# Will this change to a Trainium2 kernel pass its check?

The kernel runs 3 model parts in a row (switch, bloom560, glmedge) on the 8 cores of one Trainium2 chip. It is written with Tile and Bass and kept as a source tree under src/, which a build step joins into one file. The check builds it, runs it in the instruction-level simulator with the race detector on, and compares the outputs with a reference. The source before the change passes.

## The change

~~~diff
--- a/src/bloom560/attention.py
+++ b/src/bloom560/attention.py
@@ -16,7 +16,7 @@
     def score(self, u):
         if u % 8 == 0:
             self.wait_for(u // 8, Q, K)
-        if u == 8:
+        if u == 9:
             self.wait_for(1, TURNED)
         super().score(u)
     def turn(self, u, *only):
@@ -38,16 +38,21 @@
 def attention(k, biases):
     k.dve.wait(k.nc.scalar, biases)
     k.dve.wait(k.nc.vector, biases)
-    one, two = Projection(k, 0, (1, 0, 5, 7)), Projection(k, 1, (1, 3, 3, 1))
+    one, two = Projection(k, 0, (1, 0, 5, 7)), Projection(k, 1, (1, 3, 3, 3))
     first, second = range(3), range(3, 6)
     one.project(K)
+    one.take(K)
     one.project(Q)
+    one.take(Q)
     one.project(V, first)
     Attention(k, (one, two)).run({
-        (1, "score"): lambda: one.project(V, second), (2, "score"): lambda: two.project(K, first),
-        (2, "turn"): one.turn, (2, "mix"): lambda: two.project(K, second),
-        (3, "mix"): lambda: two.project(Q, first, one.ticks[Q]), (4, "turn"): lambda: two.project(Q, second),
-        (5, "turn"): lambda: two.project(V, first, two.ticks[K]), (6, "turn"): lambda: two.project(V, second),
-        (7, "turn"): two.turn,
+        (1, "score"): lambda: (one.project(V, second), one.take(V)),
+        (2, "score"): lambda: two.project(K, first), (2, "turn"): one.turn,
+        (3, "score"): lambda: (two.project(K, second), two.take(K)),
+        (3, "mix"): lambda: two.project(Q, first, one.ticks[Q]),
+        (4, "turn"): lambda: two.project(Q, second), (5, "score"): lambda: two.take(Q),
+        (5, "turn"): lambda: two.project(V, first, two.ticks[K]),
+        (6, "turn"): lambda: two.project(V, second), (7, "score"): lambda: two.take(V),
+        (8, "score"): two.turn,
     })
 
--- a/src/bloom560/qkv.py
+++ b/src/bloom560/qkv.py
@@ -4,28 +4,29 @@
 Q, K, V, TURNED = range(4)
 class Projection:
     def __init__(self, k, c, banks):
-        self.k, self.c, self.banks, self.ticks = k, c, banks, {}
+        self.k, self.c, self.banks, self.ticks, self.projected = k, c, banks, {}, {}
         self.z = (k.a.zall2_1 if c else k.a.zall2_0)[:]
     def project(self, m, steps=range(KIN), free=()):
-        k, a, c, nc, v, s = self.k, self.k.a, self.c, self.k.nc, self.k.nc.vector, self.k.nc.scalar
+        a, nc = self.k.a, self.k.nc
         for counter, tick in free:
             counter.wait(nc.tensor, tick)
-        cols, bank, head_a, head_b = slice(512 * c, 512 * c + 512), a.bank(self.banks[m]), slice(0, 64), slice(64, 128)
-        z = self.z.rearrange("p r k (b j) -> p k b r j", b=2)
+        bank, z = a.bank(self.banks[m]), self.z.rearrange("p r k (b j) -> p k b r j", b=2)
         for t in steps:
             last = nc.tensor.matmul(bank.rearrange("p (b r j) -> p b r j", b=2, r=8), a.wqkv2[:, t, m, :], z[:, t, :, :, :], start=t == 0, stop=t == KIN - 1)
-        if steps[-1] < KIN - 1:
-            return
-        tick = k.pe(last)
+        if steps[-1] == KIN - 1:
+            self.projected[m] = self.k.pe(last)
+    def take(self, m):
+        k, a, c, v, s = self.k, self.k.a, self.c, self.k.nc.vector, self.k.nc.scalar
+        cols, bank, head_a, head_b = slice(512 * c, 512 * c + 512), a.bank(self.banks[m]), slice(0, 64), slice(64, 128)
         if m == V:
-            k.pe.wait(s, tick)
+            k.pe.wait(s, self.projected[V])
             self.ticks[V] = [(k.act, k.act(s.activation(a.vt2[:, cols], bank, ACTF.Identity, bias=a.bias2[:, 2:3])))]
             return
-        k.pe.wait(v, tick)
+        k.pe.wait(v, self.projected[m])
         if m == K:
             self.ticks[K] = [(k.dve, k.dve(v.tensor_scalar(a.k2[:, cols], bank, a.bias2[:, 1:2], None, op0=ALU.add)))]
             return
-        k.pe.wait(s, k.pe.n)
+        k.pe.wait(s, self.projected[Q])
         one = k.act(s.activation(a.qa2[head_a, cols], bank[head_a, :], ACTF.Identity, bias=a.bias2[head_a, 3:4], scale=0.125))
         two = k.dve(v.tensor_scalar(a.qb2[head_b, cols], bank[head_b, :], a.bias2[head_b, 0:1], 0.125, op0=ALU.add, op1=ALU.mult))
         self.ticks[Q] = [(k.act, one), (k.dve, two)]
--- a/src/common/softmax.py
+++ b/src/common/softmax.py
@@ -134,7 +134,7 @@
         self.mix(n - 2)
         self.normalize(n - 4, 3)
         self.mix(n - 1)
-        warm(self.k, 1, 2)
+        warm(self.k, 1, 1)
         self.send(n - 4, 3, on_act=True)
         self.normalize(n - 1, 1)
         self.send(n - 1, 1)
--- a/src/switch/front.py
+++ b/src/switch/front.py
@@ -3,12 +3,11 @@
 from src.common.norm import mean_square
 from src.switch.config import D, EPS, KT
 TURNED = (0, 4, 5)
-def load_x(k, half):
-    x, got = k.ins["switch_x"][512 * half : 512 * half + 512, :].rearrange("(p i) f -> p i f", i=4), {}
-    for i in (0, 2):
-        ticket = k.stream.load(k.a.x1all, k.a.x1all[:, 4 * half + i : 4 * half + i + 2, :], x[:, i : i + 2, :])
-        got |= {4 * half + i: ticket, 4 * half + i + 1: ticket}
-    return got
+def load_x(k, j):
+    half, i = j // 2, 2 * (j % 2)
+    x = k.ins["switch_x"][512 * half : 512 * half + 512, :].rearrange("(p i) f -> p i f", i=4)
+    ticket = k.stream.load(k.a.x1all, k.a.x1all[:, 2 * j : 2 * j + 2, :], x[:, i : i + 2, :])
+    return {2 * j: ticket, 2 * j + 1: ticket}
 class Tokens:
     def __init__(self, k, got):
         self.k, self.got, self.ticks = k, got, {}
--- a/src/switch/sections.py
+++ b/src/switch/sections.py
@@ -20,10 +20,11 @@
         first = constants.begin(k)
         k.pool.wait(nc.tensor, first)
         warm(k, 3, 10)
-        got_x = front.load_x(k, 0)
+        got_x = front.load_x(k, 0) | front.load_x(k, 1)
         got_c = columns.direct(k, a.ga1, "switch_g_a", 6)
+        got_x |= front.load_x(k, 2)
         got_w = qkv.load_w(k, (qkv.K,))
-        got_x |= front.load_x(k, 1)
+        got_x |= front.load_x(k, 3)
         got_w |= qkv.load_w(k, (qkv.Q, qkv.V))
         x = front.Tokens(k, got_x)
         sides = constants.sides(k, first)
~~~

## Review

The diff splits Projection.project into project and take, and moves bank index three and several calls in src/bloom560/attention.py. The first question is which waits and schedule the old file holds around these hunks, and how score, turn and mix use the ticks.

~~~text
$ cat -n src/bloom560/attention.py | sed -n '1,60p'
1	from src.bloom560.qkv import K, Q, TURNED, V, Projection
2	from src.common.softmax import Units, spread
3	class Attention(Units):
4	    order = [(0, range(0, 4)), (1, range(0, 4)), (0, range(4, 8)), (1, range(7, 3, -1))]
5	    units = [(h, i, 128 * i + 128) for h, tiles in order for i in tiles]
6	    on_dve = (1, 3, 5, 7, 9, 11, 13)
7	    def __init__(self, k, projections):
8	        super().__init__(k)
9	        a, self.projections = k.a, projections
10	        self.key, self.v = a.k2, a.v2
11	        self.s, self.p, self.pt, self.nat, self.negm, self.rec, self.back = a.s2, a.p2, a.pt2, a.nat2, a.negm2, a.rec2, a.ident
12	    def wait_for(self, c, *what):
13	        for m in what:
14	            for counter, tick in self.projections[c].ticks[m]:
15	                counter.wait(self.k.nc.tensor, tick)
16	    def score(self, u):
17	        if u % 8 == 0:
18	            self.wait_for(u // 8, Q, K)
19	        if u == 8:
20	            self.wait_for(1, TURNED)
21	        super().score(u)
22	    def turn(self, u, *only):
23	        if u == 1:
24	            self.wait_for(0, V)
25	        super().turn(u, *only)
26	    def mix(self, u):
27	        if u % 8 == 0:
28	            self.wait_for(u // 8, TURNED)
29	        super().mix(u)
30	    def q(self, head, tile):
31	        return (self.k.a.qb2 if head else self.k.a.qa2)[:, 128 * tile : 128 * tile + 128]
32	    def bias(self, head, tile, n):
33	        return self.k.a.alibi2[:, head, 1024 - n : 1024]
34	    def weights(self, p, j):
35	        return p[:, 128 * j : 128 * j + 128]
36	    def sent(self, g, i, n, turned, on_act):
37	        return spread(self.k.a.mix2[64 * (g % 2) : 64 * (g % 2) + 64, :, 64 * (g // 2) : 64 * (g // 2) + 64], i, n, turned)
38	def attention(k, biases):
39	    k.dve.wait(k.nc.scalar, biases)
40	    k.dve.wait(k.nc.vector, biases)
41	    one, two = Projection(k, 0, (1, 0, 5, 7)), Projection(k, 1, (1, 3, 3, 1))
42	    first, second = range(3), range(3, 6)
43	    one.project(K)
44	    one.project(Q)
45	    one.project(V, first)
46	    Attention(k, (one, two)).run({
47	        (1, "score"): lambda: one.project(V, second), (2, "score"): lambda: two.project(K, first),
48	        (2, "turn"): one.turn, (2, "mix"): lambda: two.project(K, second),
49	        (3, "mix"): lambda: two.project(Q, first, one.ticks[Q]), (4, "turn"): lambda: two.project(Q, second),
50	        (5, "turn"): lambda: two.project(V, first, two.ticks[K]), (6, "turn"): lambda: two.project(V, second),
51	        (7, "turn"): two.turn,
52	    })
~~~

The old file waits for TURNED of the second projection at score 8 and mix 8; the diff moves the first to 9 and changes bank 1 to 3. From the import of Units at line 2: which banks do score, turn and mix in src/common/softmax.py use?

~~~text
$ cat -n src/common/softmax.py | sed -n '1,78p'
1	from src.common.arena import BF
2	from src.common.kernel import ACTF, ALU
3	from src.common.warm import warm
4	COLUMNS = (slice(0, 65), slice(65, 130))
5	def spread(half, i, n, turned):
6	    if n == 4:
7	        return [(half.rearrange("p s (b j) -> p b s j", b=2), turned.rearrange("p (b s j) -> p b s j", b=2, s=8))]
8	    pairs, at = [], 0
9	    while n:
10	        m, b, s = 2 - i % 2 if n > 1 else 1, i // 2, 4 * (i % 2)
11	        pairs.append((half[:, s : s + 4 * m, 32 * b : 32 * b + 32], turned[:, at : at + 128 * m].rearrange("p (s j) -> p s j", j=32)))
12	        i, n, at = i + m, n - m, at + 128 * m
13	    return pairs
14	class Units:
15	    key = v = s = p = pt = nat = negm = rec = back = None
16	    units = on_dve = ()
17	    def __init__(self, k):
18	        self.k, self.t, self.last = k, {}, len(self.units) - 1
19	    def wait(self, engine, *key):
20	        counter, tick = self.t[key]
21	        counter.wait(engine, tick)
22	    def mixed(self, u):
23	        return (6 + u // 4 % 2 if u < self.last else 7 - u // 4 % 2), self.units[u][1] % 4
24	    def halves(self, u):
25	        n = self.units[u][2] // 128
26	        mid = (n + 1) // 2 if u == self.last else n
27	        return [(i, lo, hi, bank) for i, lo, hi, bank in ((0, 0, mid, 4 + u % 2), (1, mid, n, 0)) if lo < hi]
28	    def score(self, u):
29	        k, nc, (head, tile, n) = self.k, self.k.nc, self.units[u]
30	        if u >= 2:
31	            self.wait(nc.tensor, "max", u - 2)
32	        out = k.a.bank(2 * (u % 2), 2)
33	        for x in range(0, n, 512):
34	            last = nc.tensor.matmul(out[:, x : min(n, x + 512)], self.q(head, tile), self.key[:, x : min(n, x + 512)], start=True, stop=True)
35	        self.t["score", u] = k.pe, k.pe(last)
36	    def maximum(self, u):
37	        k, v, (head, tile, n) = self.k, self.k.nc.vector, self.units[u]
38	        self.wait(v, "score", u)
39	        if u >= 2:
40	            self.wait(v, "exp", u - 2, 0)
41	        self.t["max", u] = k.dve, k.dve(v.tensor_tensor_reduce(
42	            out=self.s[:, u % 2, 0:n], in0=k.a.bank(2 * (u % 2), 2)[:, 0:n], in1=self.bias(head, tile, n), scale=-1.0, scalar=3.0e38,
43	            op0=ALU.add, op1=ALU.min, accum_out=self.negm[:, u : u + 1],
44	        ))
45	    def exp(self, u):
46	        k, s = self.k, self.k.nc.scalar
47	        self.wait(s, "max", u)
48	        if u >= 2:
49	            self.wait(s, "turn", u - 2, 0)
50	        for i, lo, hi, _ in self.halves(u):
51	            x = slice(128 * lo, 128 * hi)
52	            self.t["exp", u, i] = k.act, k.act(s.activation(self.p[:, u % 2, x], self.s[:, u % 2, x], ACTF.Exp, bias=self.negm[:, u : u + 1], scale=-1.0))
53	    def turn(self, u, only=slice(None)):
54	        k, nc = self.k, self.k.nc
55	        for i, lo, hi, bank in self.halves(u)[only]:
56	            self.wait(nc.tensor, "exp", u, i)
57	            if u >= 2:
58	                self.wait(nc.tensor, *(("max", u - 1) if i else ("copy", u - 2, 0)))
59	            for j in range(lo, hi):
60	                last = nc.tensor.transpose(k.a.bank(bank, dtype=BF)[:, 128 * (j - lo) : 128 * (j - lo) + 128], self.weights(self.p[:, u % 2, :], j), k.a.ident[:])
61	            self.t["turn", u, i] = k.pe, k.pe(last)
62	    def copy(self, u):
63	        k, nc = self.k, self.k.nc
64	        on_dve = u in self.on_dve or u == self.last
65	        eng, c, copy = (nc.vector, k.dve, nc.vector.tensor_copy) if on_dve else (nc.scalar, k.act, nc.scalar.copy)
66	        for i, lo, hi, bank in self.halves(u):
67	            self.wait(eng, "turn", u, i)
68	            if u >= 2 and not i:
69	                self.wait(eng, "mix", u - 2)
70	            self.t["copy", u, i] = c, c(copy(self.pt[:, u % 2, 128 * lo : 128 * hi], k.a.bank(bank, dtype=BF)[:, 0 : 128 * (hi - lo)]))
71	    def mix(self, u):
72	        k, nc, (bank, place), taken = self.k, self.k.nc, self.mixed(u), COLUMNS[self.units[u][0]]
73	        if u % 4 == 0 and u >= 8:
74	            self.wait(nc.tensor, "sent", u - 8)
75	        if u == self.last:
76	            self.wait(nc.tensor, "sent", u - 7)
77	        out, v, n = k.a.bank(bank)[:, 128 * place : 128 * place + 65], self.v[:].rearrange("p j h e -> p j (h e)"), self.units[u][2] // 128
78	        for i, lo, hi, _ in self.halves(u):
~~~

The attention file hands its callbacks to run of Units, and the diff edits warm near line 137 of src/common/softmax.py. What order does the second half of that file, including run and its tail, give to score, turn, mix, normalize, send and the callbacks?

~~~text
$ cat -n src/common/softmax.py | sed -n '79,145p'
79	            self.wait(nc.tensor, "copy", u, i)
80	            for j in range(lo, hi):
81	                last = nc.tensor.matmul(out, self.pt[:, u % 2, 128 * j : 128 * j + 128], v[:, j, taken], start=j == 0, stop=j == n - 1)
82	        self.t["mix", u] = k.pe, k.pe(last)
83	    def places(self, first, n):
84	        lo = min(self.mixed(u)[1] for u in range(first, first + n))
85	        return slice(lo, lo + n)
86	    def normalize(self, first, n):
87	        k, v, at = self.k, self.k.nc.vector, self.places(first, n)
88	        out = k.a.bank(self.mixed(first)[0]).rearrange("p (u e) -> p u e", u=4)[:, at, :]
89	        self.wait(v, "mix", first + n - 1)
90	        k.dve.wait(v, k.dve(v.reciprocal(self.rec[:, at], out[:, :, 64])))
91	        self.t["nat", first] = k.dve, k.dve(v.tensor_tensor(self.nat[:, at, :], out[:, :, 0:64], self.rec[:, at].unsqueeze(2).broadcast_to([128, n, 64]), op=ALU.mult))
92	    def send(self, first, n, on_act=False):
93	        k, nc, at, head = self.k, self.k.nc, self.places(first, n), self.units[first][0]
94	        self.wait(nc.tensor, "nat", first)
95	        turned = k.a.bank(self.mixed(first)[0], dtype=BF)[0:64, 0:512]
96	        for u in range(at.start, at.stop):
97	            last = nc.tensor.transpose(turned[:, 128 * u : 128 * u + 128], self.nat[:, u, :], self.back[:])
98	        eng, c = (nc.scalar, k.act) if on_act else (nc.vector, k.dve)
99	        k.pe.wait(eng, k.pe(last))
100	        for out, in_ in self.sent(first // 4, at.start, n, turned[:, 128 * at.start : 128 * at.stop], on_act):
101	            last = self.deliver(eng, head, out, in_, on_act)
102	        self.t["sent", first] = c, c(last)
103	    def deliver(self, eng, head, out, in_, on_act):
104	        return eng.copy(out, in_) if on_act else eng.tensor_copy(out, in_)
105	    def run(self, beside):
106	        n = self.last + 1
107	        for step in range(n):
108	            at = lambda place: beside[step, place]() if (step, place) in beside else None
109	            self.score(step)
110	            self.maximum(step)
111	            if step >= 1:
112	                self.exp(step - 1)
113	            at("score")
114	            if step >= 2:
115	                self.turn(step - 2)
116	                self.copy(step - 2)
117	            at("turn")
118	            if step >= 3:
119	                self.mix(step - 3)
120	            at("mix")
121	            if step % 4 == 3 and step >= 7:
122	                self.normalize(step - 7, 4)
123	            if step % 4 == 0 and step >= 8:
124	                self.send(step - 8, 4)
125	        self.exp(n - 1)
126	        self.turn(n - 2)
127	        self.copy(n - 2)
128	        self.turn(n - 1, slice(0, 1))
129	        self.mix(n - 3)
130	        self.turn(n - 1, slice(1, 2))
131	        self.copy(n - 1)
132	        warm(self.k, 1, 1)
133	        self.send(n - 8, 4)
134	        self.mix(n - 2)
135	        self.normalize(n - 4, 3)
136	        self.mix(n - 1)
137	        warm(self.k, 1, 2)
138	        self.send(n - 4, 3, on_act=True)
139	        self.normalize(n - 1, 1)
140	        self.send(n - 1, 1)
141	        warm(self.k, 1, 5)
~~~

Those lines showed the order: scores alternate bank pairs 0-1 and 2-3, use the upper bank only when n exceeds 512, which starts at unit 8. Hazards: bank 3 shared by K, V, TURNED and score 9; the tick waits; the load order. From the qkv hunk: how do project and turn in src/bloom560/qkv.py guard these?

~~~text
$ cat -n src/bloom560/qkv.py | sed -n '1,60p'
1	from src.bloom560.config import KIN
2	from src.common.arena import BF
3	from src.common.kernel import ACTF, ALU
4	Q, K, V, TURNED = range(4)
5	class Projection:
6	    def __init__(self, k, c, banks):
7	        self.k, self.c, self.banks, self.ticks = k, c, banks, {}
8	        self.z = (k.a.zall2_1 if c else k.a.zall2_0)[:]
9	    def project(self, m, steps=range(KIN), free=()):
10	        k, a, c, nc, v, s = self.k, self.k.a, self.c, self.k.nc, self.k.nc.vector, self.k.nc.scalar
11	        for counter, tick in free:
12	            counter.wait(nc.tensor, tick)
13	        cols, bank, head_a, head_b = slice(512 * c, 512 * c + 512), a.bank(self.banks[m]), slice(0, 64), slice(64, 128)
14	        z = self.z.rearrange("p r k (b j) -> p k b r j", b=2)
15	        for t in steps:
16	            last = nc.tensor.matmul(bank.rearrange("p (b r j) -> p b r j", b=2, r=8), a.wqkv2[:, t, m, :], z[:, t, :, :, :], start=t == 0, stop=t == KIN - 1)
17	        if steps[-1] < KIN - 1:
18	            return
19	        tick = k.pe(last)
20	        if m == V:
21	            k.pe.wait(s, tick)
22	            self.ticks[V] = [(k.act, k.act(s.activation(a.vt2[:, cols], bank, ACTF.Identity, bias=a.bias2[:, 2:3])))]
23	            return
24	        k.pe.wait(v, tick)
25	        if m == K:
26	            self.ticks[K] = [(k.dve, k.dve(v.tensor_scalar(a.k2[:, cols], bank, a.bias2[:, 1:2], None, op0=ALU.add)))]
27	            return
28	        k.pe.wait(s, k.pe.n)
29	        one = k.act(s.activation(a.qa2[head_a, cols], bank[head_a, :], ACTF.Identity, bias=a.bias2[head_a, 3:4], scale=0.125))
30	        two = k.dve(v.tensor_scalar(a.qb2[head_b, cols], bank[head_b, :], a.bias2[head_b, 0:1], 0.125, op0=ALU.add, op1=ALU.mult))
31	        self.ticks[Q] = [(k.act, one), (k.dve, two)]
32	    def turn(self):
33	        k, a, c, nc = self.k, self.k.a, self.c, self.k.nc
34	        for counter, tick in self.ticks[V]:
35	            counter.wait(nc.tensor, tick)
36	        vt = a.bank(self.banks[TURNED], dtype=BF)[:, 0:512]
37	        for i in range(4):
38	            last = nc.tensor.transpose(vt[:, 128 * i : 128 * i + 128], a.vt2[:, 512 * c + 128 * i : 512 * c + 128 * i + 128], a.ident[:])
39	        k.pe.wait(nc.scalar, k.pe(last))
40	        out = a.v2[:, 4 * c : 4 * c + 4, :, 0:64]
41	        self.ticks[TURNED] = [(k.act, k.act(nc.scalar.copy(out, vt.rearrange("p (i h e) -> p i h e", i=4, h=2))))]
~~~

The softmax lines placed warm in the tail at lines 132, 137 and 141 without showing its body, and the diff turns load_x into a call per j. Over the whole of src/, where are warm, load_x, Projection, the stream object and Stream defined and used?

~~~text
$ grep -rnE 'def warm|warm\(|load_x|Projection\(|k\.stream|class Stream|stream =|x1all|got_x' src
src/bloom560/sections.py:33:        warm(k, 3, 10)
src/bloom560/sections.py:54:        warm(k, 2, 4)
src/bloom560/sections.py:68:        warm(k, 3, 10)
src/bloom560/front.py:7:    warm(k, 4, 8)
src/bloom560/outproj.py:24:    warm(k, 3, 8)
src/bloom560/attention.py:41:    one, two = Projection(k, 0, (1, 0, 5, 7)), Projection(k, 1, (1, 3, 3, 1))
src/bloom560/load.py:4:    st, a, ins = k.stream, k.a, k.ins
src/bloom560/load.py:15:    st, a, ins = k.stream, k.a, k.ins
src/bloom560/load.py:24:        k.stream.load(k.a.wo2, k.a.wo2[:, i : i + 4, :], w[:, i : i + 4, :])
src/bloom560/load.py:29:        k.stream.load(tile, tile[:], w[:, c, :])
src/bloom560/load.py:33:    return {c: k.stream.load(tile, tile[:], w[c, :, :, :]) for c, tile in tiles.items()}
src/bloom560/load.py:36:        k.stream.load(k.a.brow2, k.a.brow2[0:1, i, :], k.ins[f"bloom560_{name}"][:].unsqueeze(0))
src/switch/sections.py:13:        pe="ps ident zeros x1all h1t w_raw qa1 qb1 k1 p1 pt1 v1 nat1 flip",
src/switch/sections.py:14:        act="ps x1all junk_s r1 ga1f h1t qf1 k1 v1 s1 negm1 p1 pt1 mix1",
src/switch/sections.py:15:        dve="ps ga1 ga1f x1all junk_v r1 h1t side sides k1 qf1 qa1 qb1 bias_a bias_b s1 negm1 pt1 rec1 nat1 mix1",
src/switch/sections.py:22:        warm(k, 3, 10)
src/switch/sections.py:23:        got_x = front.load_x(k, 0)
src/switch/sections.py:26:        got_x |= front.load_x(k, 1)
src/switch/sections.py:28:        x = front.Tokens(k, got_x)
src/switch/sections.py:124:        warm(k, 5, 2)
src/switch/sections.py:131:        warm(k, 5, 3)
src/switch/route.py:7:    g, st, a = k.ins["switch_gates"], k.stream, k.a
src/switch/route.py:16:    warm(k, 6, 9)
src/switch/front.py:6:def load_x(k, half):
src/switch/front.py:9:        ticket = k.stream.load(k.a.x1all, k.a.x1all[:, 4 * half + i : 4 * half + i + 2, :], x[:, i : i + 2, :])
src/switch/front.py:24:        self.ticks["square", i] = c, c(mean_square(nc, eng, junk[:], a.x1all[:, i, :], D, a.r1[:, i : i + 1]))
src/switch/front.py:33:        x, v = self.k.a.x1all[:, i, :], self.k.nc.vector
src/switch/front.py:45:                last = nc.tensor.transpose(a.bank(TURNED[c // 2], dtype=BF)[:, at : at + 128], a.x1all[:, i, c::KT], a.ident[:])
src/switch/plan.py:11:    **stack(A0, ("x1all", [8, 768], BF), ("h1t", [6, 1024], BF)),
src/switch/outproj.py:28:    warm(k, 6, 6)
src/switch/outproj.py:40:    warm(k, 6, 9)
src/switch/load.py:5:    st, a, pb = k.stream, k.a, k.ins["switch_pos_bias"]
src/switch/load.py:14:            k.stream.load(wo1, wo1[rows, h::2, :], w[head, :, :, :])
src/switch/load.py:16:    k.stream.load(k.a.xo, k.a.xo[:], src(k.ins["switch_x"], k.pid_sp * (32 * D), (256 * D, 4), (D, 32), (1, D)))
src/switch/load.py:22:    return [k.stream.load(tile, tile[:, n * i : n * i + n, :], w[:, n * i : n * i + n, :]) for i in range(3)]
src/switch/qkv.py:12:    return {m: k.stream.load(a.w_raw, a.w_raw[:, m, :, :], ins[f"switch_w_{'qkv'[m]}"][:, :].rearrange("(p k) c -> p k c", p=128)) for m in names}
src/common/warm.py:2:def warm(k, bank, n):
src/common/stream.py:2:class Stream:
src/common/stream.py:23:    k.stream.load(getattr(k.a, name), k.a.first_column(name)[0:1, :], k.ins["bloom560_b_o"][0:1].unsqueeze(0))
src/common/order.py:23:    k.stream.reset()
(53 lines in all)
~~~

The turn lines 34-41 wait for V before writing the TURNED bank and publish an act tick after reading it; warm's body is still unseen. The grep located the Stream class in src/common/stream.py. How does load there pick queues, semaphores and tickets, so that a changed load order matters?

~~~text
$ cat -n src/common/stream.py | sed -n '1,30p'
1	RING = 16
2	class Stream:
3	    def __init__(self, tc):
4	        self.queue = tc.nc.sync
5	        self.ring = [tc.alloc_semaphore(f"load{i}") for i in range(RING)]
6	        self.next, self.counts, self.done = 0, [0] * RING, {}
7	    def reset(self):
8	        self.counts, self.done = [0] * RING, {}
9	    def load(self, tensor, out, in_):
10	        i = self.next
11	        self.next = (i + 1) % RING
12	        sem = self.ring[i]
13	        if self.counts[i]:
14	            self.queue.wait_ge(sem, self.counts[i])
15	        self.queue.dma_start(out=out, in_=in_).then_inc(sem, 16)
16	        self.counts[i] += 16
17	        self.done.setdefault((sem, self.counts[i]), []).append(tensor[:])
18	        return sem, self.counts[i]
19	def landed(engine, *tickets):
20	    for sem, count in tickets:
21	        engine.wait_ge(sem, count)
22	def rest(k, name):
23	    k.stream.load(getattr(k.a, name), k.a.first_column(name)[0:1, :], k.ins["bloom560_b_o"][0:1].unsqueeze(0))
~~~

The grep showed load_x called at lines 23 and 26 of src/switch/sections.py. In which order do that file's sections issue loads, pass tickets and declare tile users around the changed hunk?

~~~text
$ cat -n src/switch/sections.py | sed -n '1,60p'
1	from src.bloom560 import load as bloom_load
2	from src.bloom560 import prepare
3	from src.common import columns, constants
4	from src.common.norm import LN_EXP
5	from src.common.order import finished, section
6	from src.common.stream import landed, rest
7	from src.common.warm import touch, warm
8	from src.switch import attention, experts, front, load, outproj, qkv, route
9	def attend(k):
10	    nc, a = k.nc, k.a
11	    with section(
12	        k, "switch_attention",
13	        pe="ps ident zeros x1all h1t w_raw qa1 qb1 k1 p1 pt1 v1 nat1 flip",
14	        act="ps x1all junk_s r1 ga1f h1t qf1 k1 v1 s1 negm1 p1 pt1 mix1",
15	        dve="ps ga1 ga1f x1all junk_v r1 h1t side sides k1 qf1 qa1 qb1 bias_a bias_b s1 negm1 pt1 rec1 nat1 mix1",
16	        pool=constants.ALL + " gx2 bx2 wext2 v1 mix1",
17	    ):
18	        nc.scalar.preload_act_table_set(LN_EXP)
19	        k.find_half()
20	        first = constants.begin(k)
21	        k.pool.wait(nc.tensor, first)
22	        warm(k, 3, 10)
23	        got_x = front.load_x(k, 0)
24	        got_c = columns.direct(k, a.ga1, "switch_g_a", 6)
25	        got_w = qkv.load_w(k, (qkv.K,))
26	        got_x |= front.load_x(k, 1)
27	        got_w |= qkv.load_w(k, (qkv.Q, qkv.V))
28	        x = front.Tokens(k, got_x)
29	        sides = constants.sides(k, first)
30	        for i in range(4):
31	            x.square(i)
32	            if i % 2:
33	                x.rstd(i // 2)
34	        nc.vector.wait_ge(*got_c)
35	        gain = k.dve(nc.vector.tensor_copy(a.ga1f[:], a.ga1[:]))
36	        k.dve.wait(nc.scalar, gain)
37	        for i in range(4):
38	            x.scale(i)
39	            if i % 2:
40	                x.turn(i // 2)
41	        k.find_index()
42	        got_b = load.load_bias(k)
43	        load.load_out_projection(k)
44	        load.load_own_tokens(k)
45	        route.load_gates(k)
46	        columns.direct(k, a.gm1, "switch_g_m", 6)
47	        load.load_expert(k, "gate")
48	        load.load_expert(k, "up")
49	        x.square(4)
50	        k.dve.wait(nc.vector, gain)
51	        x.out(0, 1)
52	        x.square(5)
53	        x.rstd(2)
54	        x.out(0, 0)
55	        x.out(0, 2)
56	        landed(nc.tensor, got_w[qkv.K])
57	        first_k = qkv.project(k, qkv.K, 0, x)
58	        landed(nc.tensor, got_w[qkv.Q])
59	        first_q = qkv.project(k, qkv.Q, 0, x)
60	        x.square(6)
~~~

Stream.load rotates sixteen semaphores on one queue and, for a slot already used since the last reset, waits for its earlier load before reuse; sections.py lines 23-27 issue x, column and weight loads in that ring order. How do the tickets of got_x reach readers of x1all in src/switch/front.py after the diff's renumbering?

~~~text
$ cat -n src/switch/front.py | sed -n '1,52p'
1	from src.common.arena import BF
2	from src.common.kernel import ACTF
3	from src.common.norm import mean_square
4	from src.switch.config import D, EPS, KT
5	TURNED = (0, 4, 5)
6	def load_x(k, half):
7	    x, got = k.ins["switch_x"][512 * half : 512 * half + 512, :].rearrange("(p i) f -> p i f", i=4), {}
8	    for i in (0, 2):
9	        ticket = k.stream.load(k.a.x1all, k.a.x1all[:, 4 * half + i : 4 * half + i + 2, :], x[:, i : i + 2, :])
10	        got |= {4 * half + i: ticket, 4 * half + i + 1: ticket}
11	    return got
12	class Tokens:
13	    def __init__(self, k, got):
14	        self.k, self.got, self.ticks = k, got, {}
15	    def wait(self, engine, *key):
16	        counter, tick = self.ticks[key]
17	        counter.wait(engine, tick)
18	    def square(self, i):
19	        nc, a = self.k.nc, self.k.a
20	        eng, c, junk = (nc.scalar, self.k.act, a.junk_s) if i % 2 else (nc.vector, self.k.dve, a.junk_v)
21	        eng.wait_ge(*self.got[i])
22	        if i >= 2:
23	            self.wait(eng, "square", i - 2)
24	        self.ticks["square", i] = c, c(mean_square(nc, eng, junk[:], a.x1all[:, i, :], D, a.r1[:, i : i + 1]))
25	    def rstd(self, j):
26	        a, s, act = self.k.a, self.k.nc.scalar, self.k.act
27	        r = a.r1[:, 2 * j : 2 * j + 2]
28	        for i in (2 * j, 2 * j + 1):
29	            self.wait(s, "square", i)
30	        act.wait(s, act(s.activation(r, r, ACTF.Ln, bias=EPS)))
31	        self.ticks["rstd", j] = act, act(s.activation(r, r, ACTF.Exp, scale=-0.5))
32	    def scale(self, i):
33	        x, v = self.k.a.x1all[:, i, :], self.k.nc.vector
34	        self.wait(v, "rstd", i // 2)
35	        self.ticks["scale", i] = self.k.dve, self.k.dve(v.tensor_scalar_mul(x, x, self.k.a.r1[:, i : i + 1]))
36	    def turn(self, j):
37	        a, nc, n = self.k.a, self.k.nc, j // 2
38	        for i in (2 * j, 2 * j + 1):
39	            self.wait(nc.tensor, "scale", i)
40	        for c in range(KT):
41	            if j == 2:
42	                self.wait(nc.tensor, "out", 0, c | 1)
43	            for i in (2 * j, 2 * j + 1):
44	                at = 512 * (c % 2) + 128 * (i % 4)
45	                last = nc.tensor.transpose(a.bank(TURNED[c // 2], dtype=BF)[:, at : at + 128], a.x1all[:, i, c::KT], a.ident[:])
46	            if j % 2 and c % 2:
47	                self.ticks["turned", n, c // 2] = self.k.pe, self.k.pe(last)
48	    def out(self, n, b):
49	        a, nc = self.k.a, self.k.nc
50	        eng, counter = (nc.scalar, self.k.act) if b == 1 else (nc.vector, self.k.dve)
51	        self.wait(eng, "turned", n, b)
52	        for c in (2 * b, 2 * b + 1):
~~~

The grep placed a call of k.stream.reset at line 23 of src/common/order.py, beside the section helper that sections.py imports. What becomes of the ring semaphores' counts there, and what orders them with loads, waits and tile releases?

~~~text
$ cat -n src/common/order.py | sed -n '1,70p'
1	from contextlib import contextmanager
2	class Counter:
3	    def __init__(self, tc, name, engine):
4	        self.sem, self.engine, self.n = tc.alloc_semaphore(name), engine, 0
5	        self.seen = {}
6	    def __call__(self, ins, by=1):
7	        ins.then_inc(self.sem, by)
8	        self.n += by
9	        return self.n
10	    def wait(self, engine, tick):
11	        if tick > self.seen.get(engine, 0):
12	            engine.wait_ge(self.sem, tick)
13	            self.seen[engine] = tick
14	    def reset(self):
15	        self.n, self.seen = 0, {}
16	def finished(k, counter, *names):
17	    k.early.setdefault((counter.sem, counter.n), []).extend(getattr(k.a, x)[:] for x in names)
18	@contextmanager
19	def section(k, name, **uses):
20	    counters = dict(pe=k.pe, act=k.act, dve=k.dve, pool=k.pool)
21	    for c in counters.values():
22	        c.reset()
23	    k.stream.reset()
24	    k.early, done = {}, {}
25	    with k.tc.tile_critical(name=name, done=done):
26	        yield
27	        for which, names in uses.items():
28	            c = counters[which]
29	            assert c.n, (name, which)
30	            done.setdefault((c.sem, c.n), []).extend(getattr(k.a, x)[:] for x in names.split())
31	        for key, tensors in (*k.early.items(), *k.stream.done.items()):
32	            done.setdefault(key, []).extend(tensors)
~~~

The uses of warm in the tail were found earlier, but not its body; the Counter class whose wait and call the projected ticks use stands at lines 2-15 of src/common/order.py. Over src/common, how are warm, the counter's wait and its increment written?

~~~text
$ grep -rnE 'def |class |self\.n\b|wait_ge|then_inc|seen|matmul|alloc_semaphore|clear|start=|range\(n\)' src/common
src/common/norm.py:3:def rstd(nc, out, var, eps):
src/common/norm.py:6:def mean_square(nc, engine, junk, x, n, out):
src/common/norm.py:12:def ln_stats(nc, stats, mv, chunks, eps):
src/common/warm.py:2:def warm(k, bank, n):
src/common/warm.py:4:    for _ in range(n):
src/common/warm.py:5:        k.nc.tensor.matmul(out, k.a.zeros[:, 0:128], k.a.zeros[:], start=True, stop=True)
src/common/warm.py:6:def touch(k, pe="", act="", dve="", bank=7, spare=6):
src/common/warm.py:9:        nc.tensor.matmul(k.a.bank(bank)[0:1, 0:1], column(name), k.a.zeros[:, 0:1], start=True, stop=True)
src/common/arena.py:9:def nbytes(free, dtype):
src/common/arena.py:14:class Arena:
src/common/arena.py:15:    def __init__(self, tc, *plans):
src/common/arena.py:26:    def first_column(self, name):
src/common/arena.py:31:    def bank(self, b, n=1, dtype=F32):
src/common/arena.py:34:def stack(base, *items, end=BYTES):
src/common/stream.py:2:class Stream:
src/common/stream.py:3:    def __init__(self, tc):
src/common/stream.py:5:        self.ring = [tc.alloc_semaphore(f"load{i}") for i in range(RING)]
src/common/stream.py:7:    def reset(self):
src/common/stream.py:9:    def load(self, tensor, out, in_):
src/common/stream.py:14:            self.queue.wait_ge(sem, self.counts[i])
src/common/stream.py:15:        self.queue.dma_start(out=out, in_=in_).then_inc(sem, 16)
src/common/stream.py:19:def landed(engine, *tickets):
src/common/stream.py:21:        engine.wait_ge(sem, count)
src/common/stream.py:22:def rest(k, name):
src/common/order.py:2:class Counter:
src/common/order.py:3:    def __init__(self, tc, name, engine):
src/common/order.py:4:        self.sem, self.engine, self.n = tc.alloc_semaphore(name), engine, 0
src/common/order.py:5:        self.seen = {}
src/common/order.py:6:    def __call__(self, ins, by=1):
src/common/order.py:7:        ins.then_inc(self.sem, by)
src/common/order.py:8:        self.n += by
src/common/order.py:9:        return self.n
src/common/order.py:10:    def wait(self, engine, tick):
src/common/order.py:11:        if tick > self.seen.get(engine, 0):
src/common/order.py:12:            engine.wait_ge(self.sem, tick)
src/common/order.py:13:            self.seen[engine] = tick
src/common/order.py:14:    def reset(self):
src/common/order.py:15:        self.n, self.seen = 0, {}
src/common/order.py:16:def finished(k, counter, *names):
src/common/order.py:19:def section(k, name, **uses):
(85 lines in all)
~~~

Tickets follow ring slots with the same x1all rows, and section releases tiles at final counts plus early ones from finished and the stream's tickets; warm publishes no tick there. The diff moves the vt2 turn past normalize at step 7. Where are vt2, v2, nat2, zall2 and wqkv2 placed, and what calls finished?

~~~text
$ grep -rnE 'vt2|nat2|zall2|wqkv2|finished\(|attention\(|KIN =|stack\(' src/bloom560
src/bloom560/sections.py:21:        finished(k, k.dve, "z2t")
src/bloom560/sections.py:25:        pe="ps ident vrows wraw2 ba2 wext2 bx2 wqkv2 zall2_0 zall2_1 vt2 qa2 qb2 k2 p2 pt2 v2 nat2 zeros",
src/bloom560/sections.py:26:        act="ps zeros bias2 qa2 vt2 v2 s2 negm2 p2 pt2 mix2",
src/bloom560/sections.py:27:        dve="ps cols bias2 qa2 qb2 k2 v2 alibi2 negm2 s2 pt2 rec2 nat2 mix2",
src/bloom560/sections.py:31:        touch(k, pe="wqkv2", act="qa2 vt2 v2 p2", dve="k2 qb2 s2 mix2")
src/bloom560/sections.py:40:        attention.attention(k, biases)
src/bloom560/sections.py:60:        finished(k, k.dve, "own3")
src/bloom560/sections.py:62:        finished(k, k.pe, *(f"wu2_{i}" for i in range(8)))
src/bloom560/sections.py:70:        finished(k, k.dve, *"ps st2 mv2 shift2 z3 h3t gm2f bm2f junk3 r3 strip3 w3g z4".split())
src/bloom560/plan.py:5:    **stack(WO2, ("wo2", [8, 1024], BF)),
src/bloom560/plan.py:6:    **stack(WQ2, ("wraw2", [3, 6, 128], BF), ("wqkv2", [6, 3, 128], BF), end=A0),
src/bloom560/plan.py:7:    **stack(WU2 + 16_384, ("wext2", [3, 6, 128], BF), end=WU2 + 21_504),
src/bloom560/plan.py:8:    **stack(W0 + 40_960, ("s2", [2, 1024], F32), ("p2", [2, 1024], BF), ("pt2", [2, 1024], BF), end=W0 + 57_344),
src/bloom560/plan.py:9:    **stack(W0 + 57_344, ("alibi2", [2, 1024], F32), end=WU2),
src/bloom560/plan.py:10:    **stack(
src/bloom560/plan.py:13:        ("vt2", [1024], BF), ("v2", [8, 2, 65], BF), ("nat2", [4, 64], BF), end=A0 + 22_016,
src/bloom560/plan.py:15:    **stack(A0 + 22_016, ("zall2_0", [8, 6, 64], BF), ("zall2_1", [8, 6, 64], BF), ("mix2", [8, 128], BF), ("got2", [8, 128], BF)),
src/bloom560/plan.py:16:    **stack(A0 + 22_016, ("hid2", [32, 128], BF), ("h3t", [8, 128], BF), ("z3", [1024], BF)),
src/bloom560/plan.py:17:    **stack(A0 + 38_944, ("y1b", [1024], BF), ("brow2", [2, 1024], BF), end=A0 + 45_088),
src/bloom560/plan.py:18:    **stack(
src/bloom560/attention.py:11:        self.s, self.p, self.pt, self.nat, self.negm, self.rec, self.back = a.s2, a.p2, a.pt2, a.nat2, a.negm2, a.rec2, a.ident
src/bloom560/attention.py:38:def attention(k, biases):
src/bloom560/prepare.py:38:            out = a.wqkv2[0:43, t - 1, :, :]
src/bloom560/prepare.py:41:            scaled = act(s.activation(a.wqkv2[:, t, :, :], a.wraw2[:, :, t, :], ACTF.Copy, scale=a.ga2f[:, t : t + 1]))
src/bloom560/qkv.py:8:        self.z = (k.a.zall2_1 if c else k.a.zall2_0)[:]
src/bloom560/qkv.py:16:            last = nc.tensor.matmul(bank.rearrange("p (b r j) -> p b r j", b=2, r=8), a.wqkv2[:, t, m, :], z[:, t, :, :, :], start=t == 0, stop=t == KIN - 1)
src/bloom560/qkv.py:22:            self.ticks[V] = [(k.act, k.act(s.activation(a.vt2[:, cols], bank, ACTF.Identity, bias=a.bias2[:, 2:3])))]
src/bloom560/qkv.py:38:            last = nc.tensor.transpose(vt[:, 128 * i : 128 * i + 128], a.vt2[:, 512 * c + 128 * i : 512 * c + 128 * i + 128], a.ident[:])
~~~

The plan lists vt2, v2 and nat2 consecutively in one stack call; finished has no call between lines 25 and 40. Open: which code issues on the sync queue, how direct loads, what KIN is, and what arena.bank returns?

~~~text
$ grep -rnE 'def direct|nc\.sync|self\.queue|stream\.load|st\.load|KIN\b.*=|KT\b.*=|self\.psum|self\.ps\b|getitem|return .*\[.*b \*|got_c' src
src/bloom560/config.py:2:KT, KIN, FT = D // 128, DIN // 128, F // 128
src/bloom560/sections.py:36:        k.dve.wait(k.nc.sync, biases)
src/bloom560/sections.py:56:        k.pe.wait(nc.sync, ticks[-1])
src/bloom560/sections.py:63:        k.pe.wait(nc.sync, k.pe.n)
src/bloom560/load.py:5:    k.pool.wait(k.nc.sync, zeros)
src/bloom560/load.py:8:        st.load(a.wraw2, a.wraw2[:, i, :, :], w[0:768, :].rearrange("(p k) c -> p k c", p=128))
src/bloom560/load.py:9:        st.load(a.wext2, a.wext2[0:42, i, :, :], w[768:1020, :].rearrange("(p k) c -> p k c", p=42))
src/bloom560/load.py:10:        st.load(a.wext2, a.wext2[42:43, i, 0:4, :], w[1020:1024, :].rearrange("(p k) c -> p k c", p=1))
src/bloom560/load.py:13:        st.load(ext, ext[42:43, 0:4], ins[name][1020:1024].rearrange("(p k) -> p k", p=1))
src/bloom560/load.py:20:    st.load(a.slope2, a.slope2[:], src(ins["bloom560_slope"], 0, (0, 128), (1, 2)))
src/bloom560/load.py:24:        k.stream.load(k.a.wo2, k.a.wo2[:, i : i + 4, :], w[:, i : i + 4, :])
src/bloom560/load.py:29:        k.stream.load(tile, tile[:], w[:, c, :])
src/bloom560/load.py:33:    return {c: k.stream.load(tile, tile[:], w[c, :, :, :]) for c, tile in tiles.items()}
src/bloom560/load.py:36:        k.stream.load(k.a.brow2, k.a.brow2[0:1, i, :], k.ins[f"bloom560_{name}"][:].unsqueeze(0))
src/bloom560/qkv.py:9:    def project(self, m, steps=range(KIN), free=()):
src/switch/config.py:2:KT = D // 128
src/switch/fallback.py:20:        nc.sync.dma_start(out=a.fw[:, 0, :, :], in_=gate[:, :, cols])
src/switch/fallback.py:21:        nc.sync.dma_start(out=a.fw[:, 1, :, :], in_=up[:, :, cols])
src/switch/fallback.py:22:        nc.sync.dma_start(out=a.fd[:], in_=down[:, m, :])
src/switch/sections.py:24:        got_c = columns.direct(k, a.ga1, "switch_g_a", 6)
src/switch/sections.py:34:        nc.vector.wait_ge(*got_c)
src/switch/route.py:9:        st.load(a.gall, a.gall[32 * b : 32 * b + 32, :, :], src(g, 2048 * b, (8, 32), (256, 8), (1, 8)))
src/switch/route.py:10:    st.load(a.gown, a.gown[:], src(g, k.pid_sp * 256, (2048, 4), (8, 32), (1, 8)))
src/switch/front.py:9:        ticket = k.stream.load(k.a.x1all, k.a.x1all[:, 4 * half + i : 4 * half + i + 2, :], x[:, i : i + 2, :])
src/switch/attention.py:55:    def __getitem__(self, key):
src/switch/load.py:7:        st.load(a.bias_a, a.bias_a[:], src(pb, k.half_sp * (2 * 2047), (1, 128), (1, 1920))),
src/switch/load.py:8:        st.load(a.bias_b, a.bias_b[:], src(pb, 2047 + 512 - k.half_sp * 512, (1, 128), (1, 1408))),
src/switch/load.py:14:            k.stream.load(wo1, wo1[rows, h::2, :], w[head, :, :, :])
src/switch/load.py:16:    k.stream.load(k.a.xo, k.a.xo[:], src(k.ins["switch_x"], k.pid_sp * (32 * D), (256 * D, 4), (D, 32), (1, D)))
src/switch/load.py:22:    return [k.stream.load(tile, tile[:, n * i : n * i + n, :], w[:, n * i : n * i + n, :]) for i in range(3)]
src/switch/qkv.py:12:    return {m: k.stream.load(a.w_raw, a.w_raw[:, m, :, :], ins[f"switch_w_{'qkv'[m]}"][:, :].rearrange("(p k) c -> p k c", p=128)) for m in names}
src/common/arena.py:25:        self.ps = nc.alloc_psum_tensor("ps", [128, 4096], F32)
src/common/arena.py:32:        view = self.ps[:, 512 * b : 512 * (b + n)]
src/common/stream.py:4:        self.queue = tc.nc.sync
src/common/stream.py:14:            self.queue.wait_ge(sem, self.counts[i])
src/common/stream.py:15:        self.queue.dma_start(out=out, in_=in_).then_inc(sem, 16)
src/common/stream.py:23:    k.stream.load(getattr(k.a, name), k.a.first_column(name)[0:1, :], k.ins["bloom560_b_o"][0:1].unsqueeze(0))
src/common/columns.py:7:def direct(k, tile, name, n, first=0, rows=128):
src/common/columns.py:9:    return k.stream.load(tile, tile[0:rows, 0:n], vec[first : first + rows * n].rearrange("(p c) -> p c", c=n))
src/common/columns.py:12:    return [k.stream.load(rows, rows[AT[name] : AT[name] + n, :], k.ins[name][:].rearrange("(c p) -> c p", p=128)) for name, n in TURNED]
(50 lines in all)
~~~

The last grep showed Stream on nc.sync, direct as one stream load, bank b as 512 columns of one psum tensor, and KIN as DIN // 128 without its number; the plan's six wqkv2 blocks make six likely. What does the check report for the changed kernel?

## Verdict

1. The change splits project into matmuls and take, takes PSUM later, moves TURNED of the second projection from bank 1 to bank 3, turns it after score 8, shortens one warm and issues an x load before the K weights.
2. Bank 3 weighs most. It holds K, then V, then TURNED, then score 9. V's first matmul waits for ticks[K], set at step 3. turn waits for ticks[V] (qkv.py 34-35), whose activation reads bank 3. Score 9 now waits for TURNED, whose copy reads it. Scores 3, 5 and 7 have n at most 512 and stay in bank 2.
3. Bank 1 holds Q. Score 8, the first with n above 512, waits for both Q ticks (attention.py 17-18). TURNED no longer lies there, so its wait may move to 9.
4. Ticks: each take follows its full project, and each ticks lookup follows its take. Counter.wait uses rising counts, so a stored tick is safe.
5. Cycles: at step 8 PE waits for V's activation, queued on ACT at step 7 behind exp(6); its matmuls were issued in two halves, at steps 5 and 6. No cycle appears. mix 8 runs at step 11, after the turn.
6. vt2, v2 and nat2 are stacked consecutively (plan.py 13).
7. Loads: load_x covers the same rows and ticket keys; ring slots swap, but each reuse within a section waits for its earlier load (stream.py 13-14).
8. warm publishes no tick; the remaining waits stand. The value of KIN was not printed, likely six.

Forecast: passes.

## The check

~~~text
tile_stack_switch_bloom560_glmedge.py: 40 modules, 1714 lines
Relative error of output 0 in the simulator: 4.140e-03
Relative error of output 1 in the simulator: 6.874e-03
Relative error of output 2 in the simulator: 7.981e-03
1 passed
~~~

## What the pass rests on

The check passed with relative errors of 4.140e-03, 6.874e-03 and 7.981e-03, which does not show which guard matters. The choice falls on the wait at score 9, the reader-before-writer order of bank 3. Does removing that wait alone fail the check?

The wait at u == 9 orders score 9 after the ACT copy in Projection.turn. That copy reads 512 BF columns of bank 3, the bytes of its first 256 F32 columns. Score 9 has n = 768 and writes columns 512 to 767 of bank(2, 2), the same bytes. Its other wait, on max 7, concerns DVE, and the PE waits read for step 8 do not follow that copy. Without it the matmul should race with the copy.

~~~diff
--- a/src/bloom560/attention.py
+++ b/src/bloom560/attention.py
@@ -16,8 +16,6 @@
     def score(self, u):
         if u % 8 == 0:
             self.wait_for(u // 8, Q, K)
-        if u == 9:
-            self.wait_for(1, TURNED)
         super().score(u)
     def turn(self, u, *only):
         if u == 1:
~~~

Data race: the race detector likely reports a RaceCondition on the psum tensor ps between the score 9 matmul in src/common/softmax.py line 34 and the ACT copy at the end of Projection.turn in src/bloom560/qkv.py.

~~~text
tile_stack_switch_bloom560_glmedge.py: 40 modules, 1712 lines
E   concourse.bass_interp.WorkerRaceCondition: Worker process crashed during simulation: 1 (exit code 1), 2 (exit code 1), 3 (exit code 1), 4 (exit code 1), 5 (exit code 1), 6 (exit code 1), 7 (exit code 1), 8 (exit code 1)
E   Worker 1 raised bass_rust.PsumBankConflict: PSUM bank conflict (core 0): PE WRITE(ps) and the earlier Activation READ(ps) both use PSUM bank 3, partitions 0-31, and nothing orders them: the earlier instruction is Activation instruction #110 and engine PE is only synchronized with Activation instructions through #108. Two engines may not access one 2048-byte PSUM bank within the same 32-partition quadrant at the same time, reads included and whether or not their bytes overlap (here partitions 0-127 on Activation and 0-127 on PE): the bank is one single-ported RAM per partition and the hardware does not arbitrate. On trn2 the NEFF runs to completion and NRT reports TRAINIUM_NC_ERROR_TYPE_PSUM_COLLISION (NRT_EXEC_COMPLETED_WITH_ERR, code 1004), a colliding read can return corrupted data and a colliding Activation or DVE write is mostly dropped; measured for every pairing of a PE write, an Activation read or write and a DVE read or write in one block, clean across quadrants and across banks. Order the two with a semaphore wait, or put them on different banks. (neuron-cc's scheduler f
E   Prior Instruction I-2257 : ACT TensorCopy wait:S[pe]>=122 out=[dt.bfloat16@timed_kernel/v2_207_set+520:[[1040, 128], [65, 8], [1, 64]]] in=[dt.bfloat16@ps_set+3072:[[8192, 128], [1, 512]]]  update:S[act]++1 layer=timed_kernel
E   Current Instruction I-2274 :  PE Matmult out=[dt.float32@ps_set+1536:[[4096, 128], [1, 256]]] in=[dt.bfloat16@timed_kernel/k2_205_set+512:[[1024, 128], [1, 256]], dt.bfloat16@timed_kernel/qa2_203_set+640:[[1024, 128], [1, 128]]] start_tensor_calc=True stop_tensor_calc=True tile_size=(128, 128) tile_position=(0, 0)  update:S[pe]++1 layer=timed_kernel
E   Prior READ AP: PhysicalAccessPattern(ap=[[8192, 128], [1, 512]], offset=3072, dtype=dt.bfloat16, dynamic_ap_info=None, memref='ps', memsetref='ps_set', shape_register=None, bass_ap=None)
E   Current WRITE AP: PhysicalAccessPattern(ap=[[4096, 128], [1, 256]], offset=1536, dtype=dt.float32, dynamic_ap_info=None, memref='ps', memsetref='ps_set', shape_register=None, bass_ap=None)
E   Prior Instruction Traceback:
E     File "test_sim_stack_switch_bloom560_glmedge.py", line 1161, in test_tile_stack_switch_bloom560_glmedge
E       _rtest()
E     File "test_sim_stack_switch_bloom560_glmedge.py", line 867, in test_tile_stack_switch_bloom560_glmedge
E       _ret = tile_stack_switch_bloom560_glmedge_kernel(tc, ins, outs)
E     File "src/main.py:29, in tile_stack_switch_bloom560_glmedge_kernel
E       schedule__run(k)
E     File "src/schedule.py:22, in schedule__run
E       bloom560_sections__attend(k)
E     File "src/bloom560/sections.py:40, in bloom560_sections__attend
E       bloom560_attention__attention(k, biases)
E     File "src/bloom560/attention.py:46, in bloom560_attention__attention
E       bloom560_attention__Attention(k, (one, two)).run({
E     File "src/common/softmax.py:113, in run
E       at("score")
E     File "src/common/softmax.py:108, in <lambda>
E       at = lambda place: beside[step, place]() if (step, place) in beside else None
E     File "src/bloom560/qkv.py:42, in turn
E       self.ticks[bloom560_qkv__TURNED] = [(k.act, k.act(nc.scalar.copy(out, vt.rearrange("p (i h e) -> p i h e", i=4, h=2))))]
E   Current Instruction Traceback:
E     File "test_sim_stack_switch_bloom560_glmedge.py", line 1161, in test_tile_stack_switch_bloom560_glmedge
E       _rtest()
E     File "test_sim_stack_switch_bloom560_glmedge.py", line 867, in test_tile_stack_switch_bloom560_glmedge
E       _ret = tile_stack_switch_bloom560_glmedge_kernel(tc, ins, outs)
E     File "src/main.py:29, in tile_stack_switch_bloom560_glmedge_kernel
E       schedule__run(k)
E     File "src/schedule.py:22, in schedule__run
E       bloom560_sections__attend(k)
E     File "src/bloom560/sections.py:40, in bloom560_sections__attend
E       bloom560_attention__attention(k, biases)
E     File "src/bloom560/attention.py:46, in bloom560_attention__attention
E       bloom560_attention__Attention(k, (one, two)).run({
E     File "src/common/softmax.py:109, in run
E       self.score(step)
...
E       super().score(u)
E     File "src/common/softmax.py:34, in score
E       last = nc.tensor.matmul(out[:, x : min(n, x + 512)], self.q(head, tile), self.key[:, x : min(n, x + 512)], start=True, stop=True)
E   (The other workers' errors are in this exception's `raised`, and on stderr.)
1 failed
~~~

## Why

The change moves TURNED of the second Projection from PSUM bank 1 to bank 3, and in src/bloom560/attention.py moves the score's wait for it from unit 8 to unit 9. Unit 9 has n = 768, so its score writes banks 2 and 3; the wait holds that PE write behind the ACT copy into v2 at the end of Projection.turn, which reads bank 3. With this wait alone removed, the run failed with PsumBankConflict on bank 3: PE was synchronized with ACT only through #108, and the copy was #110. The runs do not isolate the load order, the shorter warm or the split into project and take. In both passing versions, the first score to write the second TURNED's bank waited for the copy reading it; without that wait, the changed kernel failed.

Read before the verdict: src/bloom560/attention.py:1-60, src/common/softmax.py:1-78, src/common/softmax.py:79-145, src/bloom560/qkv.py:1-60, src/common/stream.py:1-30, src/switch/sections.py:1-60, src/switch/front.py:1-52, src/common/order.py:1-70.
